# Will this change to a Trainium2 kernel pass its check?

The kernel runs 3 model parts in a row (w2v, aftf, olmo1) on the 8 cores of one Trainium2 chip. It is written with Tile and Bass and kept as a source tree under src/, which a build step joins into one file. The check builds it, runs it in the instruction-level simulator with the race detector on, and compares the outputs with a reference. The source before the change passes.

## The change

~~~diff
--- a/src/aftf/enter.py
+++ b/src/aftf/enter.py
@@ -8,8 +8,12 @@
     with section(K, "enter_aftf") as s:
         ready = norms.mean_var(s, nc, sc)
         s.dve.wait(norms.rstd(s, nc, sc, EPS, a["power"][0:64, 0:1], ready))
-        s.pool.wait(s.dve.tick(norms.normalize(nc, a["zg2"][:, :], x[:, :], sc)))
-        s.pool.tick(nc.gpsimd.tensor_tensor(out=a["xC"][:, :], in0=x[:, :], in1=a["bo2"][:, :], op=ALU.add))
+        s.dve.tick(norms.normalize(nc, a["zg2"][:, :], x[:, :], sc))
         s.last(s.dve, x, a["zg2"], a["stg2"])
-        s.last(s.pool, x, a["xC"], a["bo2"], a["power"])
+        s.last(s.pool, a["power"])
+def residual(K, x):
+    a = K.A
+    with section(K, "residual_aftf") as s:
+        s.pool.tick(K.nc.gpsimd.tensor_tensor(out=a["xC"][:, :], in0=x[:, :], in1=a["bo2"][:, :], op=ALU.add))
+        s.last(s.pool, x, a["xC"], a["bo2"])
 
--- a/src/aftf/mix.py
+++ b/src/aftf/mix.py
@@ -41,6 +41,7 @@
         both = s.dve.tick(nc.vector.scalar_tensor_tensor(out=hvT[:, :], in0=v, scalar=vec[:, BV : BV + 1], in1=heT[:, :], op0=ALU.add, op1=ALU.mult))
         he = flip(K, s, a.half(3)[:, 0:512], heT, heN, heavy, s.dve, nc.vector.tensor_copy)
         hv = flip(K, s, a.half(0)[:, 0:512], hvT, hvN, both, s.act, nc.scalar.copy)
+        nc.scalar.activation(out=a["warm"][:, :], in_=a["power"][:, :], func=ACTF.Sigmoid)
         s.dve.wait(weigh(K, s, 4, heN, he))
         part = s.dve.tick(nc.vector.reciprocal(rden[:, :], a.bank(4)))
         q, full = project(K, s, 2, "wq2")
@@ -56,5 +57,5 @@
         s.dve.tick(step)
         s.last(s.pe, a["x1_d"], a["wk2"], a["wv2"], a["wq2"], a["bkrow"], a["ones"], a["ident"], a["nearT"])
         s.last(s.dve, heT, hvT, sig, heN, hvN, rden, a["mix2_s"], vec, m, *a.pair[0:3])
-        s.last(s.act, heT, hvN, sig, vec, m, a.pair[0], a.pair[1])
+        s.last(s.act, heT, hvN, sig, vec, m, a["warm"], a["power"], a.pair[0], a.pair[1])
 
--- a/src/aftf/plan.py
+++ b/src/aftf/plan.py
@@ -2,7 +2,7 @@
 KB = 1024
 PLAN = {
     "pos": (42 * KB, (128, 4, 512), BF16, 6, 9),
-    "nearT": (156 * KB + 256, (128, 1280), BF16, 0, 10),
+    "nearT": (156 * KB + 256, (128, 1280), BF16, 8, 10),
     "wq2": (22 * KB, (128, 8, 128), BF16, 6, 10),
     "wk2": (24 * KB, (128, 8, 128), BF16, 6, 10),
     "wv2": (20 * KB, (128, 8, 128), BF16, 6, 10),
--- a/src/common/mlp.py
+++ b/src/common/mlp.py
@@ -31,11 +31,13 @@
 def down(K, s, p, banks, tiles, dve=True):
     nc, a, T = K.nc, K.A, p.T
     w, hid = a[p.wdn], a[p.hid]
-    s.pe.wait(*banks.emptied[-1:])
+    ready = banks.emptied[-1:]
+    s.pe.wait(*banks.emptied[-2 * len(chunks(T)) : -len(chunks(T))])
     for j in tiles:
         for r0, nr in chunks(T):
             ps = banks.take(nr * T)
             for k in range(4):
+                s.pe.wait(*ready if k == 3 else ())
                 mm = nc.tensor.matmul(ps, lhsT=w[:, k, 128 * j : 128 * j + 128], rhs=hid[:, k, r0 * T : r0 * T + nr * T], start=k == 0, stop=k == 3)
             e, copy = (s.dve, nc.vector.tensor_copy) if dve and banks.i % 2 == 0 else (s.act, nc.scalar.copy)
             e.wait(s.pe.tick(mm))
--- a/src/schedule.py
+++ b/src/schedule.py
@@ -38,25 +38,24 @@
         rest = qkv.Rest(K, load.project(K) + load.kept(K) + load.up(K) + load.down(K) + load.after(K) + olmo1_load.vectors(K))
         attend.steps(K, both, 12, rest, head=lambda s: w2v_enter.tiles(K, s))
         scatter(K, "mixA_d", "mixA_s")
-        attend.steps(K, both, 4, rest, loads={0: olmo1_load.gate_up(K, "up00", "up01", "gate00"), 3: olmo1_load.gate_up(K, "gate01")})
+        attend.steps(K, both, 3, rest, kept=attend.FLIPS, loads={0: olmo1_load.gate_up(K, "up00", "up01", "gate00"), 2: olmo1_load.gate_up(K, "gate01")})
         project.matmuls(K, A)
         project.statistics(K, A)
         aftf_load.columns(K)
         project.norm(K, A)
         project.columns(K, A)
         gather(K, "hA_d", "hA_s")
-        attend.steps(K, both, 6)
+        attend.steps(K, both, 5, rest)
         project.bias(K, A)
         tables.load(K, ACTF.Gelu_apprx_tanh)
         olmo1_load.cast(K)
         fold = olmo1_fold.Fold(K, 0)
         olmo1_fold.steps(K, fold)
-        mlp.run(K, A, range(4), loads=aftf_load.positions(K) + aftf_load.early(K) + aftf_load.after(K) + aftf_load.up(K) + aftf_load.down(K))
-        mlp.run(K, A, downs=range(4), dve=False)
+        mlp.run(K, A, range(4), range(4), dve=False, loads=aftf_load.positions(K) + aftf_load.early(K) + aftf_load.after(K) + aftf_load.up(K))
         scatter(K, "pA_d0", "pA_s0")
         mlp.run(K, A, downs=range(4, 8), dve=False)
         pA = scatter(K, "pA_d1", "pA_s1", later=True)
-        attend.steps(K, both, 4)
+        attend.steps(K, both, 6)
         near.weigh(K)
         pA()
         scatter(K, "mixB_d", "mixB_s")
@@ -66,6 +65,7 @@
         enter.run(K, a["yA"])
         project.columns(K, aftf_groups.ENTER)
         x1 = gather(K, "x1_d", "x1_s", later=True)
+        enter.residual(K, a["yA"])
         project.matmuls(K, B)
         project.statistics(K, B)
         project.norm(K, B)
@@ -75,8 +75,9 @@
         project.bias(K, B)
         mix.run(K, aftf_load.late(K)[1:])
         scatter(K, "mix2_d", "mix2_s")
+        tables.load(K, ACTF.Gelu_apprx_tanh)
         mlp.run(K, B, (0, 1))
-        project.matmuls(K, P, olmo1_load.gate_up(K, "up11", "up10"))
+        project.matmuls(K, P, aftf_load.down(K) + olmo1_load.gate_up(K, "up11"))
         project.statistics(K, P)
         project.norm(K, P)
         mlp.run(K, B, (2,))
@@ -84,12 +85,10 @@
             project.columns(K, p)
             gather(K, p.hd, p.h)
         project.bias(K, P)
-        fold = olmo1_fold.Fold(K, 1)
-        olmo1_fold.steps(K, fold, 8)
         mlp.run(K, B, (3,), (0, 1), dve=False)
     with exchange.round_of(K, 7, "p2_0_d0", "p2_0_d1", "z3_d", "pB_d0", "pB_d1", "y0_root", "y1_root0"):
         stores.send_stripes(K, a["y0_root"], w2v.A.stripes, a["yA"])
-        mlp.run(K, C, range(4), range(4), loads=olmo1_load.gate_up(K, "gate10"))
+        mlp.run(K, C, range(4), range(4), loads=olmo1_load.gate_up(K, "gate10", "up10"))
         scatter(K, "p2_0_d0", "p2_0_s0")
         mlp.run(K, C, downs=range(4, 8))
         scatter(K, "p2_0_d1", "p2_0_s1")
@@ -102,7 +101,7 @@
         mlp.run(K, B, downs=(7,))
         mlp.run(K, D, range(4))
         tables.load(K, ACTF.Silu)
-        olmo1_fold.steps(K, fold)
+        olmo1_fold.steps(K, olmo1_fold.Fold(K, 1))
         z3()
         scatter(K, "pB_d0", "pB_s0")
         scatter(K, "pB_d1", "pB_s1")
--- a/src/w2v/plan.py
+++ b/src/w2v/plan.py
@@ -13,8 +13,8 @@
     "vT": (190 * KB, (128, 640), BF16, 1, 2),
     "qA": (135 * KB, (128, 512), BF16, 0, 6),
     "qB": (136 * KB, (128, 768), BF16, 0, 6),
-    "kT0": (137 * KB + 512, (128, 1280), BF16, 0, 5),
-    "kT1": (159 * KB, (128, 1280), BF16, 0, 5),
+    "kT0": (137 * KB + 512, (128, 1280), BF16, 0, 6),
+    "kT1": (156 * KB + 256, (128, 1280), BF16, 0, 7),
     "v": (140 * KB, (128, 10, 128), BF16, 0, 6),
     "p0": (142 * KB + 512, (128, 640), BF16, 2, 6),
     "p1": (142 * KB + 1792, (128, 640), BF16, 2, 6),
--- a/src/w2v/qkv.py
+++ b/src/w2v/qkv.py
@@ -39,7 +39,7 @@
     return cols.rearrange("p (i two) -> p i two", two=2)[:, :, odd]
 class Rest:
     CHUNKS = {2: (2, 1), 3: (2, 1), 4: (2, 1), 5: (2, 1), 8: (1, 1), 9: (1, 0), 12: (0, 1), 13: (0, 1), 14: (0, 1)}
-    WARM = {0: 3, 1: 7, 6: 2, 7: 2, 12: 2, 13: 2, 14: 2, 15: 2}
+    WARM = {0: 3, 1: 7, 6: 2, 7: 2}
     NEEDS = (5, 10, 11, 15)
     def __init__(self, K, loads):
         self.K, self.h0, self.h1, self.marks, self.loads = K, K.A["h0_0"], K.A["h0_1"], [], loads
~~~

## Review

The diff moves kT1 in src/w2v/plan.py to 156 KB + 256 and lengthens kT0 and kT1. Which tiles lie on those bytes in the w2v plan, and for which span do the last two numbers of each entry hold them?

~~~text
$ cat -n src/w2v/plan.py | sed -n '1,70p'
1	from src.common.types import BF16, F32
2	KB = 1024
3	PLAN = {
4	    **{f"xt{t}": ((46 + 2 * t) * KB, (128, 1024), BF16, 0, 0) for t in range(5)},
5	    "xe1": (56 * KB, (80, 1024), BF16, 0, 0),
6	    "sq": (147 * KB + 512, (128, 4, 1024), BF16, 0, 0),
7	    "h0_s": (58 * KB, (128, 8, 80), BF16, 0, 1),
8	    "h0_0": (0, (128, 8, 640), BF16, 0, 2),
9	    "h0_1": (10 * KB, (128, 8, 640), BF16, 0, 2),
10	    "wq1": (121 * KB, (128, 8, 128), BF16, 0, 2),
11	    "wk1": (123 * KB, (128, 8, 128), BF16, 0, 2),
12	    "wv1": (125 * KB, (128, 8, 128), BF16, 0, 2),
13	    "vT": (190 * KB, (128, 640), BF16, 1, 2),
14	    "qA": (135 * KB, (128, 512), BF16, 0, 6),
15	    "qB": (136 * KB, (128, 768), BF16, 0, 6),
16	    "kT0": (137 * KB + 512, (128, 1280), BF16, 0, 5),
17	    "kT1": (159 * KB, (128, 1280), BF16, 0, 5),
18	    "v": (140 * KB, (128, 10, 128), BF16, 0, 6),
19	    "p0": (142 * KB + 512, (128, 640), BF16, 2, 6),
20	    "p1": (142 * KB + 1792, (128, 640), BF16, 2, 6),
21	    "p2": (142 * KB + 3072, (128, 640), BF16, 2, 6),
22	    "p3": (142 * KB + 4352, (128, 640), BF16, 2, 6),
23	    **{f"pT{i}": ((181 * KB, 147 * KB + 512)[i // 2] + 4480 * (i % 2), (128, 5, 448), BF16, 2, 6) for i in range(4)},
24	    "wo1": (70 * KB, (128, 8, 1024), BF16, 0, 7),
25	    "wup1": (86 * KB, (128, 8, 512), BF16, 0, 9),
26	    "wdn1": (94 * KB, (128, 4, 1024), BF16, 0, 11),
27	    "xA": (102 * KB, (64, 1024), F32, 0, 8),
28	    "xB": (106 * KB, (96, 1024), F32, 0, 13),
29	    "xAb": (110 * KB, (64, 1024), BF16, 0, 5),
30	    "xBb": (195 * KB, (96, 1024), BF16, 0, 9),
31	    "mixA_s": (114 * KB, (128, 8, 64), BF16, 2, 4),
32	    "mixA_d": (115 * KB, (128, 8, 64), BF16, 0, 4),
33	    "mixB_s": (116 * KB, (128, 8, 96), BF16, 3, 7),
34	    "mixB_d": (117 * KB + 512, (128, 8, 96), BF16, 0, 7),
35	    "hA_s": (121 * KB, (128, 8, 64), BF16, 4, 6),
36	    "hB_s": (122 * KB, (128, 8, 96), BF16, 7, 9),
37	    "hA_d": (127 * KB, (128, 8, 512), BF16, 0, 6),
38	    "hB_d": (143 * KB, (128, 8, 768), BF16, 7, 9),
39	    "hidA": (159 * KB, (128, 4, 512), BF16, 6, 6),
40	    "hidB": (159 * KB, (128, 4, 768), BF16, 9, 11),
41	    **{f"pA_s{h}": (165 * KB + 4096 * h, (128, 8, 256), BF16, 6, 8) for h in range(2)},
42	    **{f"pA_d{h}": (173 * KB + 4096 * h, (128, 8, 256), BF16, 0, 8) for h in range(2)},
43	    **{f"pB_s{h}": (181 * KB + 6144 * h, (128, 8, 384), BF16, 11, 13) for h in range(2)},
44	    **{f"pB_d{h}": (143 * KB + 6144 * h, (128, 8, 384), BF16, 11, 13) for h in range(2)},
45	    "yA": (193 * KB, (64, 1024), BF16, 8, 10),
46	    "yB": (195 * KB, (96, 1024), BF16, 13, 14),
47	    "rows0": (22 * KB, (1, 2304), BF16, 0, 0),
48	    "rows1": (27 * KB, (1, 2688), BF16, 0, 1),
49	    "vec0": (198 * KB + 576, (128, 18), F32, 0, 2),
50	    "vec1": (197 * KB, (128, 40), F32, 0, 13),
51	    "bo1": (66 * KB, (1, 1024), BF16, 0, 7),
52	    "bd1": (68 * KB, (96, 1024), BF16, 0, 13),
53	    "st1": (62 * KB + 512, (128, 6, 16), F32, 0, 1),
54	    "stg1": (197 * KB + 768, (128, 2, 16), F32, 4, 13),
55	    "att1": (63 * KB, (128, 22, 4), F32, 2, 6),
56	    "zg": (64 * KB, (96, 1024), BF16, 4, 7),
57	}
~~~

Tile kT1 now spans 156 KB + 256 to 158 KB + 768, below hidA and hidB at 159 KB; pT3 ends at 147 KB + 512 + 2 x 4480, the same 156 KB + 256. Spans 0 to 7 and from 8 (nearT) look apart. From the diff's plan hunks: which other plan entries lie between 150 KB and 160 KB, and who uses nearT?

~~~text
$ grep -rnE '\((1[3-5][0-9]|16[0-9]) \* KB|nearT|kT1|kT0|kT\{|"warm"|"power"' src
src/olmo1/plan.py:12:    "z3_d": (135 * KB, (128, 8, 256), BF16, 11, 16),
src/olmo1/plan.py:20:    "p3_d1": (133 * KB, (128, 8, 128), BF16, 16, 17),
src/olmo1/enter.py:9:        s.dve.wait(norms.rstd(s, nc, sc, EPS, a["power"][0:32, 0:1], ready))
src/olmo1/enter.py:12:        s.last(s.pool, a["power"])
src/common/warm.py:8:    with section(K, "warm") as s:
src/common/tables.py:4:        s.act.tick(K.nc.scalar.activation(out=K.A["warm"][:, :], in_=K.A["power"][:, :], func=func))
src/common/tables.py:5:        s.last(s.act, K.A["warm"], K.A["power"])
src/common/project.py:28:        norms.rstd(s, nc, sc, p.eps, a["power"][0:T, 0:1], norms.mean_var(s, nc, sc, ready))
src/common/project.py:30:        s.last(s.pool, a["power"], a[p.scratch])
src/common/consts.py:5:    "power": (203 * KB + 256, (128, 8), F32, 0, 17),
src/common/consts.py:6:    "warm": (203 * KB + 288, (128, 8), F32, 0, 17),
src/common/consts.py:11:    K.nc.gpsimd.memset(K.A["power"][:, :], -0.5)
src/common/consts.py:12:    K.nc.scalar.copy(K.A["warm"][:, :], K.A["power"][:, :])
src/aftf/mix.py:25:        out, near = K.A.bank(bank)[:, 128 * r : 512], K.A["nearT"][:, columns(r)]
src/aftf/mix.py:57:        s.last(s.pe, a["x1_d"], a["wk2"], a["wv2"], a["wq2"], a["bkrow"], a["ones"], a["ident"], a["nearT"])
src/aftf/near.py:20:    pos, nearT = a["pos"], a["nearT"]
src/aftf/near.py:29:            emptied.append(s.act.tick(nc.scalar.copy(nearT[:, columns(r)], ps[:, 128 * r : 512])))
src/aftf/near.py:31:        s.last(s.act, nearT, a.pair[3])
src/aftf/plan.py:5:    "nearT": (156 * KB + 256, (128, 1280), BF16, 0, 10),
src/aftf/plan.py:11:    "wo2": (165 * KB, (128, 8, 1024), BF16, 9, 12),
src/aftf/plan.py:13:    "x1_d": (135 * KB, (128, 8, 512), BF16, 7, 10),
src/aftf/enter.py:10:        s.dve.wait(norms.rstd(s, nc, sc, EPS, a["power"][0:64, 0:1], ready))
src/aftf/enter.py:14:        s.last(s.pool, x, a["xC"], a["bo2"], a["power"])
src/w2v/plan.py:6:    "sq": (147 * KB + 512, (128, 4, 1024), BF16, 0, 0),
src/w2v/plan.py:14:    "qA": (135 * KB, (128, 512), BF16, 0, 6),
src/w2v/plan.py:15:    "qB": (136 * KB, (128, 768), BF16, 0, 6),
src/w2v/plan.py:16:    "kT0": (137 * KB + 512, (128, 1280), BF16, 0, 5),
src/w2v/plan.py:17:    "kT1": (159 * KB, (128, 1280), BF16, 0, 5),
src/w2v/plan.py:18:    "v": (140 * KB, (128, 10, 128), BF16, 0, 6),
src/w2v/plan.py:19:    "p0": (142 * KB + 512, (128, 640), BF16, 2, 6),
src/w2v/plan.py:20:    "p1": (142 * KB + 1792, (128, 640), BF16, 2, 6),
src/w2v/plan.py:21:    "p2": (142 * KB + 3072, (128, 640), BF16, 2, 6),
src/w2v/plan.py:22:    "p3": (142 * KB + 4352, (128, 640), BF16, 2, 6),
src/w2v/plan.py:38:    "hB_d": (143 * KB, (128, 8, 768), BF16, 7, 9),
src/w2v/plan.py:39:    "hidA": (159 * KB, (128, 4, 512), BF16, 6, 6),
src/w2v/plan.py:40:    "hidB": (159 * KB, (128, 4, 768), BF16, 9, 11),
src/w2v/plan.py:41:    **{f"pA_s{h}": (165 * KB + 4096 * h, (128, 8, 256), BF16, 6, 8) for h in range(2)},
src/w2v/plan.py:44:    **{f"pB_d{h}": (143 * KB + 6144 * h, (128, 8, 384), BF16, 11, 13) for h in range(2)},
src/w2v/enter.py:20:        first = norms.rstd(s, nc, st[:, 0:2, :], EPS, a["power"][:, 0:2], ready)
src/w2v/enter.py:29:        rows = norms.rstd(s, nc, sc, EPS, a["power"][0:ROWS, 0:1], norms.mean_var(s, nc, sc, rows))
(48 lines in all)
~~~

Of the entries printed so far, nearT and pT3 start in 150 to 158 KB; src/aftf/near.py:29 writes nearT, src/aftf/mix.py:25 reads it. In which round of src/schedule.py do attend.steps, near.weigh and the mlp runs of A come?

~~~text
$ cat -n src/schedule.py | sed -n '22,101p'
22	        K = Kernel(tc, ins, outs, arena.Arena(nc, slab, PLAN))
23	        with tc.manual_schedule():
24	            stages(K)
25	def stages(K):
26	    a, load_ = K.A, K.stream.issue
27	    A, B, (C, D), P = GROUP["A"], GROUP["B"], aftf_groups.STRIPES, aftf_groups.PROJECT
28	    load_(K, "first", load.first(K))
29	    load.entered(K)
30	    consts.make(K)
31	    qkv.zeros(K)
32	    load_(K, "late_rows", load.late_rows(K) + aftf_load.rows(K))
33	    K.read_rank()
34	    with exchange.round_of(K, 6, "h0_1", "mixA_d", "mixB_d", "hA_d", "pA_d0", "pA_d1"):
35	        w2v_enter.rows_first(K)
36	        gather(K, "h0_1", "h0_s")
37	        both = attend.Attend(K, (w2v.A, w2v.B))
38	        rest = qkv.Rest(K, load.project(K) + load.kept(K) + load.up(K) + load.down(K) + load.after(K) + olmo1_load.vectors(K))
39	        attend.steps(K, both, 12, rest, head=lambda s: w2v_enter.tiles(K, s))
40	        scatter(K, "mixA_d", "mixA_s")
41	        attend.steps(K, both, 4, rest, loads={0: olmo1_load.gate_up(K, "up00", "up01", "gate00"), 3: olmo1_load.gate_up(K, "gate01")})
42	        project.matmuls(K, A)
43	        project.statistics(K, A)
44	        aftf_load.columns(K)
45	        project.norm(K, A)
46	        project.columns(K, A)
47	        gather(K, "hA_d", "hA_s")
48	        attend.steps(K, both, 6)
49	        project.bias(K, A)
50	        tables.load(K, ACTF.Gelu_apprx_tanh)
51	        olmo1_load.cast(K)
52	        fold = olmo1_fold.Fold(K, 0)
53	        olmo1_fold.steps(K, fold)
54	        mlp.run(K, A, range(4), loads=aftf_load.positions(K) + aftf_load.early(K) + aftf_load.after(K) + aftf_load.up(K) + aftf_load.down(K))
55	        mlp.run(K, A, downs=range(4), dve=False)
56	        scatter(K, "pA_d0", "pA_s0")
57	        mlp.run(K, A, downs=range(4, 8), dve=False)
58	        pA = scatter(K, "pA_d1", "pA_s1", later=True)
59	        attend.steps(K, both, 4)
60	        near.weigh(K)
61	        pA()
62	        scatter(K, "mixB_d", "mixB_s")
63	    with exchange.round_of(K, 5, "x1_d", "hB_d", "mix2_d", "h2_d0", "h2_d1"):
64	        finish.run(K, A, ("stg2", 0), aftf_load.late(K)[:1])
65	        near.flip(K)
66	        enter.run(K, a["yA"])
67	        project.columns(K, aftf_groups.ENTER)
68	        x1 = gather(K, "x1_d", "x1_s", later=True)
69	        project.matmuls(K, B)
70	        project.statistics(K, B)
71	        project.norm(K, B)
72	        project.columns(K, B)
73	        x1()
74	        gather(K, "hB_d", "hB_s")
75	        project.bias(K, B)
76	        mix.run(K, aftf_load.late(K)[1:])
77	        scatter(K, "mix2_d", "mix2_s")
78	        mlp.run(K, B, (0, 1))
79	        project.matmuls(K, P, olmo1_load.gate_up(K, "up11", "up10"))
80	        project.statistics(K, P)
81	        project.norm(K, P)
82	        mlp.run(K, B, (2,))
83	        for p in (C, D):
84	            project.columns(K, p)
85	            gather(K, p.hd, p.h)
86	        project.bias(K, P)
87	        fold = olmo1_fold.Fold(K, 1)
88	        olmo1_fold.steps(K, fold, 8)
89	        mlp.run(K, B, (3,), (0, 1), dve=False)
90	    with exchange.round_of(K, 7, "p2_0_d0", "p2_0_d1", "z3_d", "pB_d0", "pB_d1", "y0_root", "y1_root0"):
91	        stores.send_stripes(K, a["y0_root"], w2v.A.stripes, a["yA"])
92	        mlp.run(K, C, range(4), range(4), loads=olmo1_load.gate_up(K, "gate10"))
93	        scatter(K, "p2_0_d0", "p2_0_s0")
94	        mlp.run(K, C, downs=range(4, 8))
95	        scatter(K, "p2_0_d1", "p2_0_s1")
96	        mlp.run(K, B, downs=(2, 3, 4))
97	        finish.run(K, C, ("stg2", 2), olmo1_load.gate_up(K, "gate11"))
98	        olmo1_enter.run(K, a["y2"])
99	        mlp.run(K, B, downs=(5, 6))
100	        olmo1_enter.columns(K)
101	        z3 = gather(K, "z3_d", "z3_s", later=True)
~~~

The listing has all four attend.steps calls, near.weigh and the mlp runs of A inside the first exchange.round_of block. From the call attend.steps in the diff: what do rest and FLIPS do in src/w2v/attend.py?

~~~text
$ cat -n src/w2v/attend.py | sed -n '1,80p'
1	from src.common.section import section
2	from src.common.types import ACTF, ALU, AX
3	from src.w2v.config import BLOCK
4	from src.w2v.load import BV
5	def units(g, b):
6	    q0, n = g.spans[b]
7	    return [(g, b, e, q0 + 128 * i, 128 * i) for i in range(n // 128) for e in range(2)] + [(g, b, None, q0 + n - 64, n - 64)]
8	def pieces(g, b):
9	    q, end = g.spans[b][0], sum(g.spans[b])
10	    while q < end:
11	        stop = min(end, (q // 256 + 1) * 256)
12	        yield q - g.spans[b][0], q // 256, q % 256 // 32, (stop - q) // 32
13	        q = stop
14	FLIPS = (4, 6)
15	BREAK = 2
16	class Attend:
17	    def __init__(self, K, groups):
18	        self.K, self.s, self.i = K, None, 0
19	        first, second = ([u for b in range(2) for u in units(g, b)] for g in groups)
20	        self.todo = first + [None] * BREAK + second
21	        self.exps, self.scaled, self.flipped, self.copied, self.mixed = [], [], [], [], []
22	    def into(self, s):
23	        self.s = s
24	    def ends(self, i):
25	        if not 0 <= i < len(self.todo) or not self.todo[i]:
26	            return False
27	        after = self.todo[i + 1] if i + 1 < len(self.todo) else None
28	        return not after or after[:2] != self.todo[i][:2]
29	    def at(self, i):
30	        return self.todo[i] if 0 <= i < len(self.todo) else None
31	    def step(self, rest=None):
32	        K, s, i, n = self.K, self.s, self.i, len(self.todo)
33	        if self.at(i - 4):
34	            self.copied.append(copy(K, s, self.todo[i - 4], i - 4, *self.flipped[i - 4]))
35	        elif 0 <= i - 4 < n:
36	            self.copied.append(self.copied[-1])
37	        if rest:
38	            rest.go(s, i, 0)
39	        if self.at(i):
40	            self.exps.append(weigh(K, s, self.todo[i], i, self.exps[-2:-1], [m for m, _ in self.flipped[i - 4 : i - 3]]))
41	        elif i < n:
42	            self.exps.append(self.exps[-1])
43	        if rest:
44	            rest.go(s, i, 1)
45	        if self.at(i - 3):
46	            self.flipped.append(flip(K, s, i - 3, FLIPS[(i - 3) % 2], self.scaled[i - 3], self.copied[-2:-1]))
47	        elif 0 <= i - 3 < n:
48	            self.flipped.append((self.flipped[-1][0], FLIPS[(i - 3) % 2]))
49	        if rest:
50	            rest.go(s, i, 2)
51	        if self.at(i - 1):
52	            self.scaled.append(scale(K, s, i - 1, self.exps[i - 1]))
53	        elif 0 <= i - 1 < n:
54	            self.scaled.append(self.scaled[-1])
55	        if self.ends(i - 4):
56	            self.mixed.append(mix(K, s, *self.todo[i - 4][:2], self.copied[-2:], self.mixed[-1:]))
57	        self.i += 1
58	def weigh(K, s, unit, i, pair_free, p_free):
59	    nc, a = K.nc, K.A
60	    g, b, e, q0, _ = unit
61	    q, pair, p, att = a["q" + g.name], a.pair[i % 2], a[f"p{i % 4}"], a["att1"]
62	    st = att[:, i, :]
63	    s.pe.wait(*pair_free)
64	    for half in range(2):
65	        c = BLOCK * b + 320 * half
66	        for e1 in (0, 1) if e is None else (e,):
67	            rows, kT = slice(64 * e1, 64 * e1 + 64), a[f"kT{e1}"]
68	            out, cols = (pair[rows, half, 0:320], slice(q0, q0 + 64)) if e is None else (pair[:, half, 0:320], slice(q0, q0 + 128))
69	            step = nc.tensor.matmul(out, lhsT=q[:, cols], rhs=kT[:, c : c + 320], start=True, stop=True)
70	    s.dve.wait(s.pe.tick(step))
71	    top = s.dve.tick(nc.vector.tensor_reduce(out=st[:, 0:1], in_=pair[:, :, 0:320], axis=AX.XY, op=ALU.max, negate=True))
72	    s.act.wait(top, *p_free)
73	    out = p[:, :].rearrange("p (h c) -> p h c", h=2)
74	    s.last(s.pe, q, a["kT0"], a["kT1"])
75	    s.last(s.act, pair, att, p)
76	    return s.act.tick(nc.scalar.activation(out=out, in_=pair[:, :, 0:320], func=ACTF.Exp, bias=st[:, 0:1], scale=1.0, accum_out=st[:, 1:2]))
77	def scale(K, s, i, ready):
78	    nc, p, att = K.nc, K.A[f"p{i % 4}"], K.A["att1"]
79	    st = att[:, i, :]
80	    s.dve.wait(ready)
~~~

The printed lines put 12, 4, 6 and 4 attend steps at src/schedule.py:39, 41, 48 and 59; the diff makes them 12, 3, 5 and 6. The argument kept of attend.steps was not shown. What does it do with the banks FLIPS?

~~~text
$ cat -n src/w2v/attend.py | sed -n '77,150p'
77	def scale(K, s, i, ready):
78	    nc, p, att = K.nc, K.A[f"p{i % 4}"], K.A["att1"]
79	    st = att[:, i, :]
80	    s.dve.wait(ready)
81	    s.dve.wait(s.dve.tick(nc.vector.reciprocal(st[:, 2:3], st[:, 1:2])))
82	    s.last(s.dve, p, att)
83	    return s.dve.tick(nc.vector.tensor_scalar(out=p[:, :], in0=p[:, :], scalar1=st[:, 2:3], scalar2=None, op0=ALU.mult))
84	def flip(K, s, i, bank, ready, bank_free):
85	    nc, p, ps = K.nc, K.A[f"p{i % 4}"], K.A.half(bank)
86	    s.pe.wait(ready, *bank_free)
87	    for r in range(5):
88	        step = nc.tensor.transpose(ps[:, 128 * r : 128 * r + 128], p[:, 128 * r : 128 * r + 128], K.A["ident"][:, :])
89	    s.last(s.pe, p, K.A["ident"], K.A.pair[bank // 2])
90	    return s.pe.tick(step), bank
91	def copy(K, s, unit, i, ready, bank):
92	    nc, a = K.nc, K.A
93	    _, b, e, _, c = unit
94	    cols = a.half(bank)[:, 0:640].rearrange("p (r t) -> p r t", r=5)
95	    clock, put = (s.dve, nc.vector.tensor_copy) if i % 4 == 3 else (s.act, nc.scalar.copy)
96	    clock.wait(ready)
97	    for e1 in (0, 1) if e is None else (e,):
98	        pT, n = a[f"pT{2 * b + e1}"], 64 if e is None else 128
99	        step = put(pT[:, :, c : c + n], cols[:, :, 64 * e1 : 64 * e1 + 64] if e is None else cols)
100	        s.last(clock, pT, a.pair[bank // 2])
101	    return clock.tick(step)
102	def mix(K, s, g, b, ready, bank_free):
103	    nc, a, n = K.nc, K.A, g.spans[b][1]
104	    out, mixed = a.bank(5)[:, 0:n], a[f"mix{g.name}_s"]
105	    s.pe.wait(*ready, *bank_free)
106	    for r in range(5):
107	        for e in range(2):
108	            rows, pT = slice(64 * e, 64 * e + 64), a[f"pT{2 * b + e}"]
109	            step = nc.tensor.matmul(out[rows, :], lhsT=a["v"][:, 5 * b + r, rows], rhs=pT[:, r, 0:n], start=r == 0, stop=r == 4)
110	            s.last(s.pe, pT, a["v"])
111	    s.dve.wait(s.pe.tick(step))
112	    for c, h, s0, ns in pieces(g, b):
113	        dst, src = mixed[:, s0 : s0 + ns, 32 * h : 32 * h + 32], out[:, c : c + 32 * ns].rearrange("p (s i) -> p s i", i=32)
114	        step = nc.vector.tensor_scalar(out=dst, in0=src, scalar1=a["vec1"][:, BV : BV + 1], scalar2=None, op0=ALU.add)
115	    s.last(s.dve, mixed, a["vec1"], a.pair[2])
116	    return s.dve.tick(step)
117	def steps(K, attend, n, rest=None, kept=FLIPS[:1], head=None, loads={}):
118	    with section(K, f"attend{attend.i}") as s:
119	        if head:
120	            head(s)
121	        attend.into(s)
122	        for i in range(n):
123	            attend.step(rest)
124	            if i in loads:
125	                K.stream.put(K, s, loads[i], (s.pe, s.pe.n))
126	    assert len(attend.copied) == len(attend.flipped) or attend.flipped[-1][1] in kept, "the transposes of a paused unit would be lost"
~~~

steps uses kept only in its assert at src/w2v/attend.py:126: a section may end with its last flip in a bank named there, so FLIPS also admits bank 6. From the diff hunk in src/w2v/qkv.py: what do CHUNKS, WARM and NEEDS do in Rest.go, and which steps rely on the marks when step 15 moves behind the project sections?

~~~text
$ cat -n src/w2v/qkv.py | sed -n '1,80p'
1	from src.common import warm
2	from src.common.types import ACTF, ALU
3	from src.w2v.config import BLOCK
4	from src.w2v.load import BK, BQ
5	def features(K, ps, w, cols):
6	    for k in range(8):
7	        step = K.nc.tensor.matmul(ps, lhsT=K.A[w][:, k, :], rhs=cols(k), start=k == 0, stop=k == 7)
8	    return step
9	def values(K, ps, cols):
10	    for k in range(8):
11	        step = K.nc.tensor.matmul(ps, lhsT=cols(k), rhs=K.A["wv1"][:, k, :], start=k == 0, stop=k == 7)
12	    return step
13	def zeros(K):
14	    for e in range(2):
15	        K.nc.gpsimd.memset(K.A[f"kT{e}"][64 - 64 * e : 128 - 64 * e, :], 0.0)
16	def keys(K, s, clock, c, n, ps, full):
17	    nc = K.nc
18	    clock.wait(full)
19	    for e in range(2):
20	        kT, rows = K.A[f"kT{e}"], slice(64 * e, 64 * e + 64)
21	        out, bias = kT[rows, c : c + n], K.A["vec0"][rows, BK : BK + 1]
22	        if clock is s.act:
23	            step = nc.scalar.activation(out=out, in_=ps[rows, :], func=ACTF.Identity, bias=bias)
24	        else:
25	            step = nc.vector.tensor_scalar(out=out, in0=ps[rows, :], scalar1=bias, scalar2=None, op0=ALU.add)
26	        s.last(clock, kT, K.A["vec0"])
27	    return clock.tick(step)
28	def queries(K, s, g, c, n, ps, full):
29	    q, b = K.A["q" + g], K.A["vec0"][:, BQ : BQ + 1]
30	    s.dve.wait(full)
31	    s.last(s.dve, q, K.A["vec0"])
32	    return s.dve.tick(K.nc.vector.tensor_scalar(out=q[:, c : c + n], in0=ps, scalar1=b, scalar2=0.125, op0=ALU.add, op1=ALU.mult))
33	def valued(K, s, clock, t, n, ps, full):
34	    clock.wait(full)
35	    s.last(clock, K.A["v"])
36	    copy = K.nc.scalar.copy if clock is s.act else K.nc.vector.tensor_copy
37	    return clock.tick(copy(K.A["v"][:, t : t + n, :], ps.rearrange("p (t f) -> p t f", f=128)))
38	def parity(cols, odd):
39	    return cols.rearrange("p (i two) -> p i two", two=2)[:, :, odd]
40	class Rest:
41	    CHUNKS = {2: (2, 1), 3: (2, 1), 4: (2, 1), 5: (2, 1), 8: (1, 1), 9: (1, 0), 12: (0, 1), 13: (0, 1), 14: (0, 1)}
42	    WARM = {0: 3, 1: 7, 6: 2, 7: 2, 12: 2, 13: 2, 14: 2, 15: 2}
43	    NEEDS = (5, 10, 11, 15)
44	    def __init__(self, K, loads):
45	        self.K, self.h0, self.h1, self.marks, self.loads = K, K.A["h0_0"], K.A["h0_1"], [], loads
46	        self.free = {5: [], 7: []}
47	        self.pieces = self.all()
48	    def go(self, s, i, place):
49	        K, self.s = self.K, s
50	        n = self.CHUNKS.get(i, (0, 0))[place] if place < 2 else 0
51	        for _ in range(n):
52	            next(self.pieces)
53	        if not place and i in self.NEEDS:
54	            s.pe.wait(*self.marks)
55	        if place == 2 and i in self.WARM:
56	            bank = 7 if 5 < i < 12 else 5
57	            s.pe.wait(*self.free[bank])
58	            warm.matmuls(K, K.A.bank(bank), self.WARM[i])
59	            s.last(s.pe, K.A["ident"], K.A.pair[bank // 2])
60	    def project(self, bank, cols, w, tokens, by, block=1):
61	        ps = self.K.A.bank(bank)[:, cols]
62	        self.s.pe.wait(*self.free[bank])
63	        for k in range(8):
64	            step = self.K.nc.tensor.matmul(ps, lhsT=self.K.A[w][:, k, :], rhs=tokens(k), start=k == 0, stop=k == 7)
65	            if k < 7 and k % by == by - 1:
66	                yield
67	        self.full = self.s.pe.tick(step)
68	        self.s.last(self.s.pe, self.K.A[w], self.K.A[f"h0_{block}"])
69	    def ready(self, bank, mark):
70	        self.free[bank] = [mark]
71	        self.s.last(mark[0], self.K.A.pair[bank // 2])
72	        self.marks.append(mark)
73	    def all(self):
74	        K, h0, h1 = self.K, self.h0, self.h1
75	        first, rest = (lambda k: h1[:, :, 80 * k : 80 * k + 64]), (lambda k: h1[:, :, 80 * k + 64 : 80 * k + 80])
76	        five, seven = K.A.bank(5), K.A.bank(7)
77	        yield from self.project(7, slice(0, 512), "wk1", first, 2)
78	        K.stream.put(K, self.s, self.loads, self.full)
79	        self.ready(7, keys(K, self.s, self.s.act, BLOCK, 512, seven, self.full))
80	        yield
~~~

Rest.go showed that step 15 holds the wait on all marks; step 14 issues gate01 before it. Open hazards: gate01 bytes, a flip kept in bank 6 through the project sections, kT1 bytes, attention around the mlp banks, and the weakened wait of down. How does src/common/mlp.py take banks and what does emptied hold?

~~~text
$ cat -n src/common/mlp.py | sed -n '1,75p'
1	from src.common.section import section
2	from src.common.types import ACTF
3	def chunks(T):
4	    n = 8 if 8 * T <= 512 else 4
5	    return [(r, n) for r in range(0, 8, n)]
6	class Banks:
7	    def __init__(self, K, s):
8	        self.K, self.s, self.i, self.emptied = K, s, 0, []
9	    def take(self, n):
10	        self.s.pe.wait(*self.emptied[-2:-1] if self.i > 1 else ())
11	        self.i += 1
12	        return self.K.A.bank(6 + (self.i - 1) % 2)[:, 0:n]
13	    def give(self, mark):
14	        self.emptied.append(mark)
15	        return mark
16	def up(K, s, p, banks, tiles):
17	    nc, a, T = K.nc, K.A, p.T
18	    h, w, hid = a[p.hd], a[p.wup], a[p.hid]
19	    for j in tiles:
20	        for r0, nr in chunks(T):
21	            ps = banks.take(nr * T)
22	            for k in range(8):
23	                cols = h[:, r0 : r0 + nr, T * k : T * k + T]
24	                mm = nc.tensor.matmul(ps, lhsT=w[:, k, 128 * j : 128 * j + 128], rhs=cols, start=k == 0, stop=k == 7)
25	            s.act.wait(s.pe.tick(mm))
26	            b, out = a[p.vec][:, p.bup + j : p.bup + j + 1], hid[:, j, r0 * T : r0 * T + nr * T]
27	            s.last(s.pe, h, w)
28	            s.last(s.act, hid, a[p.vec], a.pair[3])
29	            banks.give(s.act.tick(nc.scalar.activation(out=out, in_=ps, func=ACTF.Gelu_apprx_tanh, bias=b)))
30	            yield
31	def down(K, s, p, banks, tiles, dve=True):
32	    nc, a, T = K.nc, K.A, p.T
33	    w, hid = a[p.wdn], a[p.hid]
34	    s.pe.wait(*banks.emptied[-1:])
35	    for j in tiles:
36	        for r0, nr in chunks(T):
37	            ps = banks.take(nr * T)
38	            for k in range(4):
39	                mm = nc.tensor.matmul(ps, lhsT=w[:, k, 128 * j : 128 * j + 128], rhs=hid[:, k, r0 * T : r0 * T + nr * T], start=k == 0, stop=k == 3)
40	            e, copy = (s.dve, nc.vector.tensor_copy) if dve and banks.i % 2 == 0 else (s.act, nc.scalar.copy)
41	            e.wait(s.pe.tick(mm))
42	            out = a[f"{p.ps}{j // 4}"]
43	            s.last(s.pe, w, hid)
44	            s.last(e, out, a.pair[3])
45	            banks.give(e.tick(copy(out[:, r0 : r0 + nr, T * (j % 4) : T * (j % 4) + T], ps.rearrange("p (s t) -> p s t", t=T))))
46	            yield
47	def run(K, p, ups=(), downs=(), loads=(), dve=True):
48	    a = K.A
49	    with section(K, f"mlp_{p.hid}_{len(ups)}{len(downs)}") as s:
50	        banks = Banks(K, s)
51	        for steps in (up(K, s, p, banks, ups), down(K, s, p, banks, downs, dve)):
52	            for _ in steps:
53	                if banks.i == 1:
54	                    K.stream.put(K, s, loads, (s.pe, 1))
~~~

src/common/mlp.py:10-12 puts every mlp bank in banks 6 and 7, and in the changed runs with both ups and downs the first down waits on the Gelu of tile 2 or later, then on the last one before k equals 3; with downs alone emptied starts empty. So the down hazard comes out safe within a section. From the section import: which lines define the section and its waits?

~~~text
$ grep -rnE '^ *(def|class|return|for|with|if|assert|self\.|nc\.|tc\.|raise|elif|else|ps)|bank|pair|half' src/common/section.py
3:def whole(t):
4:    return t[tuple(slice(None) for _ in t.shape)]
5:class Clock:
6:    def __init__(self, section, engine, sem):
7:        self.section, self.engine, self.sem, self.n, self.seen = section, engine, sem, 0, {}
8:    def tick(self, step):
10:        self.n += 1
11:        return self, self.n
12:    def wait(self, *marks):
13:        for clock, n in marks:
14:            if clock.section is self.section and self.seen.get(clock, 0) < n:
15:                self.seen[clock] = n
16:                self.engine.wait_ge(clock.sem, n)
17:class Section:
18:    def __init__(self, nc, sems, done):
19:        self.done, self.at_end, self.loads = done, {}, {}
20:        self.sp = Clock(self, nc.sync, None)
21:        self.clocks = [Clock(self, getattr(nc, e), sem) for e, sem in zip(ENGINES, sems)]
22:        self.pe, self.act, self.dve, self.pool = self.clocks
23:    def free(self, mark, *tensors):
24:        self.done.setdefault((mark[0].sem, mark[1]), []).extend(map(whole, tensors))
25:    def last(self, clock, *tensors):
26:        for t in tensors:
27:            self.at_end[clock, t.name] = t
28:    def close(self):
29:        for (clock, _), t in self.at_end.items():
30:            self.free((clock, clock.n), t)
31:        for c in self.clocks:
32:            if c.n:
33:                self.done.setdefault((c.sem, c.n), [])
35:def section(K, name):
37:    with K.nc.named_scope(name), K.tc.tile_critical(name=name, done=done):
~~~

src/common/section.py:12-16 shows that a wait acts within its own section alone; the grep did not show the arena or project banks. The bank 6 flip and the earlier and later loads stay open: where do wdn2 and its neighbours lie?

~~~text
$ grep -rnE '^    (\*\*\{f)?"(up|gate|wg|w|p2|wdn2|wup2|raw|st|h2|xC|bo2|hid|mix2|fold|y|he|hv|sig|rden|z)[^=]*\(.*KB|plan.*bank|ps = .*(bank|pair|half)|def (put|issue)' src
src/olmo1/down.py:8:            ps = a.bank(2 * half + ch % 2)
src/olmo1/down.py:21:    ps = a.half(6)[:, 0:256]
src/olmo1/down.py:34:        ps = a.bank(4)[:, 0 : 32 * tiles]
src/olmo1/plan.py:11:    "z3_s": (67 * KB, (128, 8, 32), BF16, 15, 16),
src/olmo1/plan.py:12:    "z3_d": (135 * KB, (128, 8, 256), BF16, 11, 16),
src/olmo1/plan.py:13:    **{f"hid3_s{q}": ((62 + q) * KB, (128, 2, 256), BF16, 16, 17) for q in range(4)},
src/olmo1/plan.py:16:    "y1T": (66 * KB, (128, 256), BF16, 15, 17),
src/olmo1/plan.py:21:    "y3T0": (67 * KB, (128, 384), BF16, 17, 17),
src/olmo1/plan.py:22:    "y3T1": (66 * KB + 512, (128, 128), BF16, 17, 17),
src/olmo1/plan.py:23:    "y3_0": (121 * KB, (32, 1536), BF16, 17, 17),
src/olmo1/plan.py:24:    "y3_1": (124 * KB, (32, 512), BF16, 17, 17),
src/olmo1/enter.py:19:            ps = a.half(4 + half)
src/common/stream.py:7:    def put(self, K, s, loads, *marks):
src/common/stream.py:18:    def issue(self, K, name, loads):
src/common/mlp.py:21:            ps = banks.take(nr * T)
src/common/mlp.py:37:            ps = banks.take(nr * T)
src/common/consts.py:6:    "warm": (203 * KB + 288, (128, 8), F32, 0, 17),
src/common/finish.py:10:            ps = a.bank(h)[:, 0 : 4 * T]
src/aftf/mix.py:8:    ps = a.bank(bank)
src/aftf/near.py:24:            ps = a.half(6 + r % 2)
src/aftf/plan.py:6:    "wq2": (22 * KB, (128, 8, 128), BF16, 6, 10),
src/aftf/plan.py:7:    "wk2": (24 * KB, (128, 8, 128), BF16, 6, 10),
src/aftf/plan.py:8:    "wv2": (20 * KB, (128, 8, 128), BF16, 6, 10),
src/aftf/plan.py:9:    "wup2": (26 * KB, (128, 8, 512), BF16, 6, 14),
src/aftf/plan.py:10:    "wdn2": (34 * KB, (128, 4, 1024), BF16, 6, 14),
src/aftf/plan.py:11:    "wo2": (165 * KB, (128, 8, 1024), BF16, 9, 12),
src/aftf/plan.py:14:    "heT": (62 * KB, (128, 512), BF16, 10, 10),
src/aftf/plan.py:15:    "hvT": (63 * KB, (128, 512), BF16, 10, 10),
src/aftf/plan.py:16:    "sig": (64 * KB, (128, 512), BF16, 10, 10),
src/aftf/plan.py:17:    "heN": (65 * KB, (128, 4, 128), BF16, 10, 10),
src/aftf/plan.py:18:    "hvN": (66 * KB, (128, 4, 128), BF16, 10, 10),
src/aftf/plan.py:19:    "rden": (114 * KB, (128, 512), F32, 10, 10),
src/aftf/plan.py:20:    "mix2_s": (119 * KB, (128, 8, 64), BF16, 10, 12),
src/aftf/plan.py:21:    "mix2_d": (120 * KB, (128, 8, 64), BF16, 10, 12),
src/aftf/plan.py:22:    "xC": (110 * KB, (64, 1024), F32, 8, 15),
src/aftf/plan.py:23:    "zg2": (205 * KB, (64, 1024), BF16, 8, 15),
src/aftf/plan.py:24:    **{f"h2_s{h}": (124 * KB + 512 + 512 * h, (128, 8, 32), BF16, 12, 14) for h in range(2)},
src/aftf/plan.py:25:    **{f"h2_d{h}": ((127 + 4 * h) * KB, (128, 8, 256), BF16, 10, 14) for h in range(2)},
src/aftf/plan.py:26:    **{f"hid2_{h}": ((155 + 2 * h) * KB, (128, 4, 256), BF16, 14, 14) for h in range(2)},
src/aftf/plan.py:27:    **{f"p2_{h}_s{j}": ((165 + 8 * h + 2 * j) * KB, (128, 8, 128), BF16, 14, 15) for h in range(2) for j in range(2)},
(63 lines in all)
~~~

The entry lines gave src/aftf/plan.py with wdn2 held from 6 and src/common/stream.py:7 with put, but neither gate01's bytes nor the project banks. From the Arena of src/schedule.py:22: what do the last two plan numbers do?

~~~text
$ cat -n src/common/arena.py | sed -n '1,75p'
1	from src.common.types import BF16, F32
2	SIZE = 207 * 1024
3	PAIRS = 4
4	ROOT = {"y0_root": [1280, 1024], "y1_root0": [256, 1024], "y1_root1": [256, 1024], "y2_root0": [256, 1536], "y2_root1": [256, 512]}
5	def width(shape, dtype):
6	    n = 4 if dtype == F32 else 2
7	    for d in shape[1:]:
8	        n *= d
9	    return n
10	def check(plan):
11	    rows = [(o, o + width(s, t), a, b, n) for n, (o, s, t, a, b) in plan.items()]
12	    for i, (lo, hi, a, b, n) in enumerate(rows):
13	        assert hi <= SIZE and lo % 32 == 0, f"{n} ends at {hi}"
14	        for lo2, hi2, a2, b2, n2 in rows[:i]:
15	            assert hi <= lo2 or hi2 <= lo or b < a2 or b2 < a, f"{n} and {n2} share bytes in stages {max(a, a2)}..{min(b, b2)}"
16	class Arena:
17	    def __init__(self, nc, slab, plan):
18	        check(plan)
19	        base = nc.lookup_mloc(slab).addr
20	        self.t = {n: nc.alloc_sbuf_tensor_at(n, list(s), t, offset=base + o) for n, (o, s, t, _, _) in plan.items()}
21	        for name, shape in ROOT.items():
22	            self.t[name] = nc.dram_tensor(name, shape, BF16)
23	        self.pair = [nc.alloc_psum_tensor(f"pair{i}", [128, 2, 512], F32) for i in range(PAIRS)]
24	    def __getitem__(self, name):
25	        return self.t[name]
26	    def bank(self, i):
27	        return self.pair[i // 2][:, i % 2, :]
28	    def half(self, i):
29	        return self.pair[i // 2][:, i % 2, :].bitcast(BF16)
~~~

src/common/arena.py:10-15 uses the stages only in a byte check; old nearT held exactly kT1's new bytes from 0 to 10, so no further entry shares them up to 7, and nearT from 8 passes. Open are bank 6, gate01 and attention around the mlp banks. Where do the project sections of src/common/project.py take their banks while flip 11 waits in bank 6?

~~~text
$ cat -n src/common/project.py | sed -n '1,60p'
1	from src.common import norms
2	from src.common.section import section
3	from src.common.types import ACTF, ALU
4	def matmuls(K, p, loads=()):
5	    nc, a, T = K.nc, K.A, p.T
6	    mix, w = a[p.mix], a[p.w]
7	    with section(K, "project_" + p.x) as s:
8	        for half, bank in enumerate(p.halves):
9	            ps, cols = a.bank(bank)[0:T, :], slice(512 * half, 512 * half + 512)
10	            if p.bias_row:
11	                nc.tensor.matmul(ps, lhsT=a["ones"][0:1, 0:T], rhs=a[p.bias_row][0:1, cols], start=True, stop=False)
12	                s.last(s.pe, a["ones"], a[p.bias_row])
13	            for r in range(8):
14	                mm = nc.tensor.matmul(ps, lhsT=mix[:, r, :], rhs=w[:, r, cols], start=r == 0 and not p.bias_row, stop=r == 7)
15	                if half == r == 0:
16	                    K.stream.put(K, s, loads, s.pe.tick(mm))
17	            s.free(s.pe.tick(mm), a.pair[bank // 2])
18	        s.last(s.pe, mix, w)
19	def statistics(K, p):
20	    nc, a, T = K.nc, K.A, p.T
21	    x, xb, sc = a[p.x], a[p.xb], a[p.scratch][0:T, p.row, :]
22	    with section(K, "stats_" + p.x) as s:
23	        for half, bank in enumerate(p.halves):
24	            ps, cols = a.bank(bank), slice(512 * half, 512 * half + 512)
25	            s.dve.wait(s.dve.tick(nc.vector.tensor_tensor(out=x[:, cols], in0=xb[:, cols], in1=ps[0:T, :], op=ALU.add)))
26	            s.last(s.dve, a.pair[bank // 2])
27	            ready = s.dve.tick(nc.vector.bn_stats(out=sc[:, 2 + 6 * half : 8 + 6 * half], in_=x[:, cols]))
28	        norms.rstd(s, nc, sc, p.eps, a["power"][0:T, 0:1], norms.mean_var(s, nc, sc, ready))
29	        s.last(s.dve, x, xb)
30	        s.last(s.pool, a["power"], a[p.scratch])
31	def norm(K, p):
32	    nc, a, T = K.nc, K.A, p.T
33	    x, z, sc = a[p.x], a[p.z], a[p.scratch][0:T, p.row, :]
34	    with section(K, "norm_" + p.x) as s:
35	        s.dve.tick(norms.normalize(nc, z[0:T, :], x[:, :], sc))
36	        s.last(s.dve, x, z, a[p.scratch])
37	def bias(K, p):
38	    x, after = K.A[p.x], K.A[p.after]
39	    with section(K, "bias_" + p.x) as s:
40	        s.pool.tick(K.nc.gpsimd.tensor_tensor(out=x[:, :], in0=x[:, :], in1=after[0 : p.T, :], op=ALU.add))
41	        s.last(s.pool, x, after)
42	def columns(K, p):
43	    nc, a, T = K.nc, K.A, p.T
44	    z, h, vec = a[p.z], a[p.h], a[p.vec]
45	    with section(K, "columns_" + p.h) as s:
46	        for half, clock in enumerate((s.dve, s.act)):
47	            ps, chunks = a.half(p.banks[half]), (range(5), range(5, 8))[half]
48	            for i, k in enumerate(chunks):
49	                x = z[p.at : p.at + T, :].rearrange("p (f k) -> p f k", k=8)[:, :, k]
50	                step = nc.tensor.transpose(ps[:, T * i : T * i + T], x, a["ident"][p.at : p.at + T, p.at : p.at + T])
51	            clock.wait(s.pe.tick(step))
52	            for i, k in enumerate(chunks):
53	                g, b = vec[:, p.gain + k : p.gain + k + 1], vec[:, p.bias + k : p.bias + k + 1]
54	                out, in_ = h[:, k, :], ps[:, T * i : T * i + T]
55	                if half:
56	                    step = nc.scalar.activation(out=out, in_=in_, func=ACTF.Identity, bias=b, scale=g)
57	                else:
58	                    step = nc.vector.tensor_scalar(out=out, in0=in_, scalar1=g, scalar2=b, op0=ALU.mult, op1=ALU.add)
59	            clock.tick(step)
60	            s.last(clock, h, vec, a.pair[p.banks[half] // 2])
~~~

src/common/project.py:9 and :47 take banks from p.halves and p.banks, so whether bank 6 is hit was not shown. From those field names: what values does halves have for group A, whose columns section runs while flip 11 of unit 11 waits in bank 6?

~~~text
$ grep -rnE 'halves|banks *[=:]|banks=|"gate(0|1)|"gate|"up0|"up1|gate\{|up\{|wo1"' src
src/olmo1/gateup.py:7:    with section(K, f"gateup{q}") as s:
src/olmo1/gateup.py:10:            for i, w in enumerate(("gate", "up")):
src/olmo1/plan.py:3:AT = {"gate00": 0, "gate01": 8, "up00": 46, "up01": 54, "gate10": 16, "gate11": 86, "up10": 8, "up11": 54}
src/olmo1/plan.py:4:SPAN = {"gate00": (3, 15), "up00": (3, 15), "gate01": (3, 6), "up01": (3, 6), "gate10": (13, 16), "up10": (8, 16), "gate11": (13, 16), "up11": (8, 16)}
src/olmo1/fold.py:6:        self.todo = [(w, k) for w in ("up", "gate") for k in range(8)]
src/schedule.py:41:        attend.steps(K, both, 4, rest, loads={0: olmo1_load.gate_up(K, "up00", "up01", "gate00"), 3: olmo1_load.gate_up(K, "gate01")})
src/schedule.py:79:        project.matmuls(K, P, olmo1_load.gate_up(K, "up11", "up10"))
src/schedule.py:92:        mlp.run(K, C, range(4), range(4), loads=olmo1_load.gate_up(K, "gate10"))
src/schedule.py:97:        finish.run(K, C, ("stg2", 2), olmo1_load.gate_up(K, "gate11"))
src/common/mlp.py:50:        banks = Banks(K, s)
src/common/project.py:8:        for half, bank in enumerate(p.halves):
src/common/project.py:23:        for half, bank in enumerate(p.halves):
src/aftf/groups.py:3:ENTER = SimpleNamespace(T=MINE, at=0, z="zg2", h="x1_s", vec="vec2", gain=GA, bias=BA, banks=(4, 5))
src/aftf/groups.py:4:PROJECT = SimpleNamespace(T=MINE, mix="mix2_d", w="wo2", bias_row=None, halves=(0, 2), xb="xC", x="xC", z="zg2", scratch="stg2", row=1, eps=EPS, after="bd2")
src/aftf/groups.py:7:        T=32, at=32 * h, z="zg2", h=f"h2_s{h}", vec="vec2", gain=GM, bias=BM, banks=((4, 5), (0, 2))[h], hd=f"h2_d{h}", wup="wup2", hid=f"hid2_{h}", bup=BUP,
src/w2v/groups.py:7:        T=g.mine, mix=f"mix{n}_d", w="wo1", bias_row="bo1", halves=((0, 2), (6, 7))["AB".index(n)], xb=f"x{n}b", x="x" + n, z="zg", h=f"h{n}_s", scratch="stg1", row="AB".index(n), vec="vec1", gain=GM, bias=BM, eps=EPS,
src/w2v/groups.py:8:        after="bd1", banks=banks, hd=f"h{n}_d", wup="wup1", hid="hid" + n, bup=BUP, wdn="wdn1", ps=f"p{n}_s", pd=f"p{n}_d", y="y" + n, at=0,
src/w2v/plan.py:24:    "wo1": (70 * KB, (128, 8, 1024), BF16, 0, 7),
src/w2v/enter.py:96:    return [[empty(K, s, clock, K.A["h0_0"][:, k, c : c + n], chunk(K, 2 * g, k, n), k, full) for k in ks][-1] for clock, ks in halves(s)]
src/w2v/enter.py:97:def halves(s):
src/w2v/enter.py:110:    for half, (clock, ks) in enumerate(halves(s)):
src/w2v/load.py:34:    return [blocked(K, "wo1", "w2v_w_o")]
~~~

The grep showed A's halves as banks 0 and 2 and gate01 at 8 KB, but it did not show the banks of A's columns, set through a variable at src/w2v/groups.py:8. Bank 6 therefore stays open at that place. Does the changed kernel pass the check?

## Verdict

1. The change splits attention 12, 3, 5, 6 instead of 12, 4, 6, 4, so units 20 and 21 are weighed after mlp A. It moves kT1, starts nearT at stage 8, weakens the first wait of down and moves loads.
2. Bytes: hidA starts at 159 KB in stage 6, where kT1 lay. kT1 now takes 156 KB + 256 to 158 KB + 768. The old nearT held exactly those bytes for stages 0 to 10, and src/common/arena.py:10-15 refuses sharing, so kT1 until 7 and nearT from 8 are apart. pT3 ends at 156 KB + 256.
3. down: take waits for the mark before the last (src/common/mlp.py:10), which covers hid tiles 0 to 2 in A; k equal to 3 waits for the last. For B with tile 3 alone, its first mark is waited for and its second before k equals 3.
4. gate01 is issued after step 14. Rest has its last chunk there (src/w2v/qkv.py:41), h0_1 is read by PE, and the load waits on the PE count after the later flip.
5. Flip 16 stays in bank 4 while mlp A uses banks 6 and 7. Flip 11 stays in bank 6; A's project halves are banks 0 and 2.
6. The risk that weighs most is open: the banks of A's columns section were not read. Bank 6 there would overwrite flip 11 and give wrong values. It is likely not used, so a pass is likely.

Forecast: passes.

## The check

~~~text
tile_stack_w2v_aftf_olmo1.py: 39 modules, 1463 lines
Relative error of output 0 in the simulator: 3.680e-03
Relative error of output 1 in the simulator: 4.888e-03
Relative error of output 2 in the simulator: 5.939e-03
1 passed
~~~

## What the pass rests on

The check passed with relative errors up to 5.939e-03; the banks of A's columns stay unread. Units 20 and 21 are now weighed after mlp A writes hidA at 159 KB. Does the kernel fail when kT1 alone returns to its old place and stage bound?

The new address of kT1 keeps the keys alive while mlp A writes hidA at 159 KB to 163 KB. The last attend section has six steps, and its steps 20 and 21 still read kT1 at src/w2v/attend.py:67-69. With kT1 back at 159 KB and its stage bound at 5, the byte check of src/common/arena.py:15 should stay silent, but the Gelu outputs should overwrite the keys. The weigh matmul should then read bytes last written through hidA, which the simulator should refuse as a bad read.

~~~diff
--- a/src/w2v/plan.py
+++ b/src/w2v/plan.py
@@ -14,7 +14,7 @@
     "qA": (135 * KB, (128, 512), BF16, 0, 6),
     "qB": (136 * KB, (128, 768), BF16, 0, 6),
     "kT0": (137 * KB + 512, (128, 1280), BF16, 0, 6),
-    "kT1": (156 * KB + 256, (128, 1280), BF16, 0, 7),
+    "kT1": (159 * KB, (128, 1280), BF16, 0, 5),
     "v": (140 * KB, (128, 10, 128), BF16, 0, 6),
     "p0": (142 * KB + 512, (128, 640), BF16, 2, 6),
     "p1": (142 * KB + 1792, (128, 640), BF16, 2, 6),
~~~

The build likely succeeds, and the simulator should stop at a PE matmul of src/w2v/attend.py:69 that reads kT1, with a message that its bytes are potentially conflicting with hidA.

~~~text
tile_stack_w2v_aftf_olmo1.py: 39 modules, 1463 lines
E   concourse.bass_interp.WorkerFailure: Worker process crashed during simulation: 1 (exit code 1), 2 (exit code 1), 3 (exit code 1), 4 (exit code 1), 5 (exit code 1), 6 (exit code 1), 7 (exit code 1), 8 (exit code 1)
E   Worker 1 raised RuntimeError: Attempt to read data for sbuf tensor timed_kernel/kT1_116 (id: 29) accessed memory that's potentially conflicting with
E     - timed_kernel/hidA_141 (debug: Some(OpDebugInfo(OpDebugInfoData { op_name: None, tensorizer_id: None, filename: Some("tile_stack_w2v_aftf_olmo1.py"), lineno: Some(423), bass_funcname: Some("common_arena__Arena.__init__"), kernel_name: Some("test_tile_stack_w2v_aftf_olmo1:timed_kernel"), 
E    [len(self.mem_ids) = 154]
E   caused by RuntimeError: in instruction I-1539: OpDebugInfo(OpDebugInfoData { op_name: None, tensorizer_id: None, filename: Some("tile_stack_w2v_aftf_olmo1.py"), lineno: Some(927), bass_funcname: Some("w2v_attend__weigh"), kernel_name: Some("test_tile_stack_w2v_aftf_olmo1:timed_kernel/attend20"), 
E   (The other workers' errors are in this exception's `raised`, and on stderr.)
1 failed
~~~

## Why

The change moves attend steps 20 and 21, which weigh units against kT0 and kT1, behind the mlp run of group A in src/schedule.py. That run writes hidA at 159 KB, where kT1 lay before; src/w2v/plan.py now puts kT1 at 156 KB + 256, below hidA. The changed kernel passed. With kT1 alone back at 159 KB and its last stage at 5, the build went through, and a read of kT1 in attend20, in weigh, was refused as potentially conflicting with hidA. The runs do not isolate the other edits, such as the wait of down or flip 11 kept in bank 6.

In these runs, kT1 held where its last weigh came before hidA's writes or its bytes lay apart, and failed where hidA overwrote it before that weigh.

Read before the verdict: src/w2v/plan.py:1-70, src/schedule.py:22-101, src/w2v/attend.py:1-80, src/w2v/attend.py:77-150, src/w2v/qkv.py:1-80, src/common/mlp.py:1-75, src/common/arena.py:1-75, src/common/project.py:1-60.
